# Will this change to a Trainium2 kernel pass its check?

The kernel runs 3 model parts in a row (siglip, confl, internlm) on the 8 cores of one Trainium2 chip. It is written with Tile and Bass and kept as a source tree under src/, which a build step joins into one file. The check builds it, runs it in the instruction-level simulator with the race detector on, and compares the outputs with a reference. The source before the change passes.

## The change

~~~diff
--- a/src/common/exchange.py
+++ b/src/common/exchange.py
@@ -3,7 +3,6 @@
     return nc.gpsimd.remote_dma_broadcast_einops(out, src, remote_sem=sem, local_sem=s.sent, repeat="R p f -> S p R f")
 def scatter(nc, s, out, src, sem):
     return nc.gpsimd.remote_dma_broadcast_einops(out, src, remote_sem=sem, local_sem=s.sent, rearrange="R (S i) u f -> S (R i) u f")
-def credit(nc, s, sem, *bufs):
-    i = nc.gpsimd.remote_sem_update_broadcast(sem, s.sent, release=list(bufs))
-    assert i.ins.remote_sem_inc() == ARRIVE, i.ins.remote_sem_inc()
+def prepare(nc, s):
+    nc.gpsimd.remote_sem_update_broadcast(s.hello, s.sent, release=[])
 
--- a/src/common/sems.py
+++ b/src/common/sems.py
@@ -1,12 +1,12 @@
 LOCAL = """zero up_pe up_act dn_pe dn_act dn_dve at_s at_m at_e at_r at_p at_t
-at_c at_v at_x con_pool con_dve col_act fin fin1 fin2 fin3 pw_in
+at_c at_v at_x con_pool con_dve col_dve fin fin1 fin2 fin3 pw_in
 vec_in1 vec_in2 vec_in3 qk_pe qk_dve qk_act v_pe
 v_act v_dve res_pe h1_act h1_dve vec_in cst_dve vec_pe vec_dve rot_pe rot_dve
 rot_act tab_pe tab_dve norm_in row_in glu_pe glu_act glu_dve cv_pe cv_dve cv_tr
-cv_act sent norm_in2 kt_pe kt_act il_pe il_dve il_act il_sq fold_dve il_fold
+cv_act sent kt_pe kt_act il_pe il_dve il_act il_sq fold_dve il_fold
 fold_pe fold_w fold_k hand_pe y_dve""".split()
 HALVES = ["own_pe", "own_dve", "own_act", "res_in"]
-REMOTE = ["gat0", "gat1", "sct00", "sct01", "sct10", "sct11", "conv", "yout0", "yout1", "yout2", "last", "free"]
+REMOTE = ["gat0", "gat1", "sct00", "sct01", "sct10", "sct11", "conv", "yout0", "yout1", "yout2", "last", "free", "hello"]
 class Sems:
     def __init__(self, tc):
         for n in LOCAL:
--- a/src/confl/plan.py
+++ b/src/confl/plan.py
@@ -39,12 +39,12 @@
 def norm_rows(nc, s, ins, rows):
     for i, n in enumerate(NORM):
         for j in range(2):
-            nc.gpsimd.dma_start(out=rows[2 * i + j, :], in_=ins["confl_" + ("g_", "b_")[j] + n]).then_inc(s.row_in, 16)
+            nc.sync.dma_start(out=rows[2 * i + j, :], in_=ins["confl_" + ("g_", "b_")[j] + n]).then_inc(s.row_in, 16)
 def norms(nc, a, s, rows):
     nc.sync.wait_ge(s.row_in, 160)
     for g in range(4):
         src = rows[:, 256 * g : 256 * g + 256].unsqueeze(0).broadcast_to([32, 10, 256])
-        nc.sync.dma_start(out=a["normL"][32 * g : 32 * g + 32, :, :], in_=src).then_inc(s.norm_in2, 16)
+        nc.sync.dma_start(out=a["normL"][32 * g : 32 * g + 32, :, :], in_=src).then_inc(s.norm_in, 16)
 def load_last(nc, a, stream, ins, which):
     name, k = ("f2up", 8) if which == F2UP else ("f2down", 4)
     stream.load(nc.sync, which, a[f"cw_{name}"][:, :, :], rows(ins[f"confl_w_{name}"], k))
--- a/src/confl/tables.py
+++ b/src/confl/tables.py
@@ -32,5 +32,5 @@
 def loaded(nc, s, stream):
     for i, _ in plan.ROW.values():
         nc.tensor.wait_ge(*stream.at(i))
-    nc.vector.wait_ge(s.norm_in2, 64)
+    nc.vector.wait_ge(s.norm_in, 192)
 
--- a/src/prologue.py
+++ b/src/prologue.py
@@ -1,4 +1,4 @@
-from src.common import consts, vectors
+from src.common import consts, exchange, vectors
 from src.common.exchange import ARRIVE
 from src.confl import plan as cplan
 from src.internlm import plan as iplan
@@ -11,7 +11,7 @@
     vectors.load(nc.sync, vs, a["rowS"], s.vec_in, slice(splan.FIRST))
     splan.load(nc, a, stream, ins)
     consts.make(nc, a, s)
-    qkv.clear(nc, a, s)
+    exchange.prepare(nc, s)
     cplan.vectors(vc, vt, ins)
     iplan.vectors(vc, vt, ins)
     cplan.vectors_pid(vc, ins, pid)
@@ -22,15 +22,15 @@
     nc.tensor.wait_ge(s.con_dve, 1)
     ps = a.f32(7, vs.w)
     vectors.columns(nc, a, vs, a["rowS"], ps, (s.vec_in, 16 * splan.FIRST), s.vec_pe, slice(0, 18))
-    nc.scalar.wait_ge(s.vec_pe, 1)
-    nc.scalar.copy(a["biasA"][:, :], ps[:, 0:9])
-    nc.scalar.copy(a["gainA"][:, :], ps[:, 9:18]).then_inc(s.col_act, 1)
+    nc.vector.wait_ge(s.vec_pe, 1)
+    nc.vector.tensor_copy(a["biasA"][:, :], ps[:, 0:9])
+    nc.vector.tensor_copy(a["gainA"][:, :], ps[:, 9:18]).then_inc(s.col_dve, 1)
     return pid
 def weights(nc, a, s, stream, ins, rows):
-    splan.load_rows(nc, a, s, stream, ins)
     cplan.norm_rows(nc, s, ins, rows)
     nc.sync.wait_ge(s.gat[1], ARRIVE)
     splan.load_rest(nc, a, s, stream, ins)
+    splan.load_rows(nc, a, s, stream, ins)
     cplan.load(nc, a, stream, ins)
     cplan.norms(nc, a, s, rows)
 def later(nc, a, s, stream, ins):
@@ -64,7 +64,7 @@
     iplan.values(nc, a, stream, ins, 6, 8)
 def columns(nc, a, s, vs, vt, vc):
     ps = a.f32(7, vs.w)
-    nc.tensor.wait_ge(s.col_act, 1)
+    nc.tensor.wait_ge(s.col_dve, 1)
     vectors.columns(nc, a, vs, a["rowS"], ps, (s.vec_in1, 16 * (len(vs.loads) - splan.FIRST)), s.vec_pe, slice(18, None))
     vectors.keep(nc, ps, a["vecS"][:, 0 : vs.w], (s.vec_pe, 2), s.vec_dve)
     for i, (vec, row, sem, out) in enumerate(((vt, "rowT", s.vec_in3, "taps"), (vc, "rowC", s.vec_in2, "vecC"))):
--- a/src/schedule.py
+++ b/src/schedule.py
@@ -175,7 +175,7 @@
         nc.scalar.wait_ge(s.yout2, 16 * 4)
         nc.scalar.wait_ge(s.il_dve, 13)
         nc.scalar.nop().then_inc(s.fin3, 1)
-        nc.gpsimd.wait_ge(s.sent, 16 * (24 + 14 + 16 + 4 + 4))
+        nc.gpsimd.wait_ge(s.sent, 16 * (1 + 24 + 14 + 16 + 4 + 4))
         nc.gpsimd.wait_ge(s.last, 16 * 4)
         nc.gpsimd.nop().then_inc(s.fin2, 1)
     for i in (0, 2, 1):
--- a/src/siglip/plan.py
+++ b/src/siglip/plan.py
@@ -15,13 +15,13 @@
 def load(nc, a, stream, ins):
     g = lambda n: ins[f"siglip_{n}"]
     for i, n in enumerate(("w_q", "w_k", "w_v")):
-        stream.load(nc.sync, WQ + i, a["sw_qkv"][:, i, :, :], rows(g(n), 9))
+        stream.load(nc.scalar, WQ + i, a["sw_qkv"][:, i, :, :], rows(g(n), 9))
 def load_rows(nc, a, s, stream, ins):
     g = lambda n: ins[f"siglip_{n}"]
     for i, n in ((BO, "b_o"), (BD, "b_down")):
         stream.load(nc.sync, i, a["brow"][:, i - BO, :], g(n).rearrange("(g w) -> g w", g=4))
     for i, n in enumerate(("g_m", "b_m")):
-        spread(nc.gpsimd, a["normS"][:, i, :], g(n), s.norm_in)
+        spread(nc.sync, a["normS"][:, i, :], g(n), s.norm_in)
 def load_rest(nc, a, s, stream, ins):
     g = lambda n: ins[f"siglip_{n}"]
     put = lambda i, out, in_: stream.load(nc.sync, i, out, in_)
--- a/src/siglip/qkv.py
+++ b/src/siglip/qkv.py
@@ -7,14 +7,13 @@
 ACT = mybir.ActivationFunctionType
 BANKS = (4, 7, 5, 6)
 def clear(nc, a, s):
-    nc.gpsimd.wait_ge(s.con_pool, 1)
     for n in ("sw_o", "qT", "kT", "mixT"):
         x = nc.gpsimd.memset(a[n][64:128, :, :], 0.0)
     x.then_inc(s.zero, 1)
 FOLD = 3
 def fold(nc, a, s, stream, part):
     t, w, ps, bias = nc.tensor, a["sw_qkv"], a.f32(FOLD, 6), a["biasA"]
-    t.wait_ge(s.col_act, 1)
+    t.wait_ge(s.col_dve, 1)
     t.wait_ge(*stream.at(plan.WQ + part))
     for hd in range(HEADS):
         out = ps[0:DH, 2 * part + hd : 2 * part + hd + 1]
@@ -22,12 +21,11 @@
             x = t.matmul(out, w[:, part, c, hd * DH : hd * DH + DH], bias[:, c : c + 1], start=c == 0, stop=c == K - 1, skip_group_check=True)
     part == 2 and x.then_inc(s.fold_pe, 1)
 def scale(nc, a, s, stream, i):
-    nc.vector.wait_ge(s.col_act, 1)
     nc.vector.wait_ge(*stream.at(plan.WQ + i))
     gain = a["gainA"][:, :].unsqueeze(2).broadcast_to([128, K, QKV])
     nc.vector.tensor_tensor(a["sg_qkv"][:, i, :, :], a["sw_qkv"][:, i, :, :], gain, ALU.mult).then_inc(s.fold_w, 1)
 def scale_k(nc, a, s, stream):
-    nc.scalar.wait_ge(s.col_act, 1)
+    nc.scalar.wait_ge(s.col_dve, 1)
     nc.scalar.wait_ge(*stream.at(plan.WK))
     for c in range(K):
         x = nc.scalar.activation(a["sg_qkv"][:, 1, c, :], a["sw_qkv"][:, 1, c, :], ACT.Copy, scale=a["gainA"][:, c : c + 1])
--- a/src/siglip/start.py
+++ b/src/siglip/start.py
@@ -11,6 +11,7 @@
         entry.settle(nc, a, s, h)
         own.launch(nc, a, s, h, -1, W, h == 0)
         qkv.scale(nc, a, s, stream, 2 * h)
+    qkv.clear(nc, a, s)
     qkv.scale_k(nc, a, s, stream)
     for part in range(3):
         qkv.fold(nc, a, s, stream, part)
~~~

## Review

The diff merges norm_in2 into norm_in, replaces col_act with col_dve, drops qkv.clear's wait on con_pool, moves qkv.clear and adds a hello semaphore. The question from those hunks: which lines of src/ increment or wait on norm_in, norm_in2, row_in, col_act, con_pool, con_dve, zero and vec_pe, and who calls exchange.credit?

~~~text
$ grep -rnE 'norm_in|row_in|col_act|con_pool|con_dve|s\.zero|s\.vec_pe|credit|s\.free|s\.sent|fold_w|qkv\.clear|"norm[SL]"' src
src/prologue.py:14:    qkv.clear(nc, a, s)
src/prologue.py:22:    nc.tensor.wait_ge(s.con_dve, 1)
src/prologue.py:24:    vectors.columns(nc, a, vs, a["rowS"], ps, (s.vec_in, 16 * splan.FIRST), s.vec_pe, slice(0, 18))
src/prologue.py:25:    nc.scalar.wait_ge(s.vec_pe, 1)
src/prologue.py:27:    nc.scalar.copy(a["gainA"][:, :], ps[:, 9:18]).then_inc(s.col_act, 1)
src/prologue.py:38:    nc.sync.wait_ge(s.vec_pe, 4)
src/prologue.py:67:    nc.tensor.wait_ge(s.col_act, 1)
src/prologue.py:68:    vectors.columns(nc, a, vs, a["rowS"], ps, (s.vec_in1, 16 * (len(vs.loads) - splan.FIRST)), s.vec_pe, slice(18, None))
src/prologue.py:69:    vectors.keep(nc, ps, a["vecS"][:, 0 : vs.w], (s.vec_pe, 2), s.vec_dve)
src/prologue.py:72:        vectors.columns(nc, a, vec, a[row], ps, (sem, 16 * len(vec.loads)), s.vec_pe)
src/prologue.py:73:        vectors.keep(nc, ps, a[out][:, 0 : vec.w], (s.vec_pe, 3 + i), s.vec_dve)
src/schedule.py:43:    cqkv.clear(nc, a, s)
src/schedule.py:178:        nc.gpsimd.wait_ge(s.sent, 16 * (24 + 14 + 16 + 4 + 4))
src/internlm/mix.py:34:    sem, rounds = ((s.sct[1][0], 7), (s.sct[1][1], 7), (s.conv, 2), (s.free, 1))[n]
src/common/outputs.py:6:        nc.gpsimd.remote_dma_broadcast_einops(out, part, remote_sem=sem, local_sem=s.sent, repeat="R u i w -> S R u i w")
src/common/outputs.py:9:    nc.gpsimd.remote_dma_broadcast_einops(every, part, remote_sem=sem, local_sem=s.sent, repeat="R q i w -> S (R i) q w")
src/common/consts.py:9:    p.affine_select(ident[:, :], ident[:, :], [[-1, 128]], ALU.is_equal, 0.0, base=0, channel_multiplier=1).then_inc(s.con_pool, 1)
src/common/consts.py:12:    v.wait_ge(s.con_pool, 1)
src/common/consts.py:28:    v.tensor_scalar(a["selgh"][:, :], selg[:, :], 0.5, None, ALU.mult).then_inc(s.con_dve, 1)
src/common/plan.py:44:    yield chain(86272, 94464, ("normS", BF, 128, 2, 288), ("normL", BF, 128, 10, 256))
src/common/exchange.py:3:    return nc.gpsimd.remote_dma_broadcast_einops(out, src, remote_sem=sem, local_sem=s.sent, repeat="R p f -> S p R f")
src/common/exchange.py:5:    return nc.gpsimd.remote_dma_broadcast_einops(out, src, remote_sem=sem, local_sem=s.sent, rearrange="R (S i) u f -> S (R i) u f")
src/common/exchange.py:6:def credit(nc, s, sem, *bufs):
src/common/exchange.py:7:    i = nc.gpsimd.remote_sem_update_broadcast(sem, s.sent, release=list(bufs))
src/common/sems.py:2:at_c at_v at_x con_pool con_dve col_act fin fin1 fin2 fin3 pw_in
src/common/sems.py:5:rot_act tab_pe tab_dve norm_in row_in glu_pe glu_act glu_dve cv_pe cv_dve cv_tr
src/common/sems.py:6:cv_act sent norm_in2 kt_pe kt_act il_pe il_dve il_act il_sq fold_dve il_fold
src/common/sems.py:7:fold_pe fold_w fold_k hand_pe y_dve""".split()
src/confl/chain.py:24:    return a["normL"][:, 2 * n, :], a["normL"][:, 2 * n + 1, :]
src/confl/tables.py:35:    nc.vector.wait_ge(s.norm_in2, 64)
src/confl/plan.py:42:            nc.gpsimd.dma_start(out=rows[2 * i + j, :], in_=ins["confl_" + ("g_", "b_")[j] + n]).then_inc(s.row_in, 16)
src/confl/plan.py:44:    nc.sync.wait_ge(s.row_in, 160)
src/confl/plan.py:47:        nc.sync.dma_start(out=a["normL"][32 * g : 32 * g + 32, :, :], in_=src).then_inc(s.norm_in2, 16)
src/siglip/chain.py:9:    own.normalize(nc, a, s, h, 0, W, EPS, a["normS"][:, 0, :], a["normS"][:, 1, :])
src/siglip/attn.py:13:    nc.vector.wait_ge(s.norm_in, 128)
src/siglip/plan.py:24:        spread(nc.gpsimd, a["normS"][:, i, :], g(n), s.norm_in)
src/siglip/plan.py:31:    nc.sync.wait_ge(s.zero, 1)
src/siglip/qkv.py:10:    nc.gpsimd.wait_ge(s.con_pool, 1)
src/siglip/qkv.py:13:    x.then_inc(s.zero, 1)
src/siglip/qkv.py:17:    t.wait_ge(s.col_act, 1)
(46 lines in all)
~~~

The grep showed norm_in written by src/siglip/plan.py:24 and waited at 128 in src/siglip/attn.py:13, norm_in2 at 64 in src/confl/tables.py:35, s.zero awaited by nc.sync at src/siglip/plan.py:31, and no caller of credit. Following the moved load_rows and clear: in what order does src/prologue.py issue the loads and clear, and what sits at line 38?

~~~text
$ cat -n src/prologue.py | sed -n '1,75p'
1	from src.common import consts, vectors
2	from src.common.exchange import ARRIVE
3	from src.confl import plan as cplan
4	from src.internlm import plan as iplan
5	from src.siglip import entry, qkv
6	from src.siglip import plan as splan
7	def first(nc, a, s, stream, ins, vs, vc, vt):
8	    pid = nc.scalar.partition_id()
9	    entry.load(nc, a, s, ins, pid)
10	    splan.vectors(vs, ins)
11	    vectors.load(nc.sync, vs, a["rowS"], s.vec_in, slice(splan.FIRST))
12	    splan.load(nc, a, stream, ins)
13	    consts.make(nc, a, s)
14	    qkv.clear(nc, a, s)
15	    cplan.vectors(vc, vt, ins)
16	    iplan.vectors(vc, vt, ins)
17	    cplan.vectors_pid(vc, ins, pid)
18	    vectors.load(nc.sync, vs, a["rowS"], s.vec_in1, slice(splan.FIRST, None))
19	    vectors.load(nc.sync, vt, a["rowT"], s.vec_in3)
20	    vectors.load(nc.sync, vc, a["rowC"], s.vec_in2, slice(-cplan.PIDS))
21	    vectors.load(nc.scalar, vc, a["rowC"], s.vec_in2, slice(-cplan.PIDS, None))
22	    nc.tensor.wait_ge(s.con_dve, 1)
23	    ps = a.f32(7, vs.w)
24	    vectors.columns(nc, a, vs, a["rowS"], ps, (s.vec_in, 16 * splan.FIRST), s.vec_pe, slice(0, 18))
25	    nc.scalar.wait_ge(s.vec_pe, 1)
26	    nc.scalar.copy(a["biasA"][:, :], ps[:, 0:9])
27	    nc.scalar.copy(a["gainA"][:, :], ps[:, 9:18]).then_inc(s.col_act, 1)
28	    return pid
29	def weights(nc, a, s, stream, ins, rows):
30	    splan.load_rows(nc, a, s, stream, ins)
31	    cplan.norm_rows(nc, s, ins, rows)
32	    nc.sync.wait_ge(s.gat[1], ARRIVE)
33	    splan.load_rest(nc, a, s, stream, ins)
34	    cplan.load(nc, a, stream, ins)
35	    cplan.norms(nc, a, s, rows)
36	def later(nc, a, s, stream, ins):
37	    wait = lambda sem, n: nc.sync.wait_ge(sem, ARRIVE * n)
38	    nc.sync.wait_ge(s.vec_pe, 4)
39	    wait(s.gat[1], 2)
40	    iplan.keys(nc, a, stream, ins, range(1))
41	    wait(s.sct[0][1], 2)
42	    iplan.keys(nc, a, stream, ins, range(1, 4))
43	    wait(s.sct[1][1], 2)
44	    iplan.values(nc, a, stream, ins, 0, 2)
45	    wait(s.sct[0][1], 3)
46	    iplan.keys(nc, a, stream, ins, range(4, 6))
47	    wait(s.sct[1][1], 3)
48	    iplan.values(nc, a, stream, ins, 2, 3)
49	    iplan.keys(nc, a, stream, ins, range(6, 7))
50	    wait(s.gat[1], 4)
51	    iplan.values(nc, a, stream, ins, 4, 6)
52	    cplan.load_last(nc, a, stream, ins, cplan.F2UP)
53	    wait(s.sct[1][1], 4)
54	    cplan.load_last(nc, a, stream, ins, cplan.F2DOWN)
55	    wait(s.gat[1], 5)
56	    iplan.weights(nc, a, stream, ins, range(1))
57	    iplan.keys(nc, a, stream, ins, range(7, 8))
58	    wait(s.conv, 1)
59	    iplan.weights(nc, a, stream, ins, range(1, 3))
60	    wait(s.sct[1][1], 5)
61	    iplan.last(nc, a, stream, ins)
62	    wait(s.sct[1][1], 6)
63	    iplan.values(nc, a, stream, ins, 3, 4)
64	    iplan.values(nc, a, stream, ins, 6, 8)
65	def columns(nc, a, s, vs, vt, vc):
66	    ps = a.f32(7, vs.w)
67	    nc.tensor.wait_ge(s.col_act, 1)
68	    vectors.columns(nc, a, vs, a["rowS"], ps, (s.vec_in1, 16 * (len(vs.loads) - splan.FIRST)), s.vec_pe, slice(18, None))
69	    vectors.keep(nc, ps, a["vecS"][:, 0 : vs.w], (s.vec_pe, 2), s.vec_dve)
70	    for i, (vec, row, sem, out) in enumerate(((vt, "rowT", s.vec_in3, "taps"), (vc, "rowC", s.vec_in2, "vecC"))):
71	        ps = a.f32((2, 4)[i], vec.w)
72	        vectors.columns(nc, a, vec, a[row], ps, (sem, 16 * len(vec.loads)), s.vec_pe)
73	        vectors.keep(nc, ps, a[out][:, 0 : vec.w], (s.vec_pe, 3 + i), s.vec_dve)
74	    for eng in (nc.scalar, nc.vector, nc.tensor):
75	        eng.wait_ge(s.vec_dve, 3)
~~~

prologue.py showed clear right after consts.make, load_rows ahead of the gat wait, and nc.sync at line 38 waiting for vec_pe 4. Following vectors.columns, vectors.load and vectors.keep from lines 11 to 73: what do the lines of src/common/vectors.py wait on and which engine runs each?

~~~text
$ grep -rnE . src/common/vectors.py
1:class Vectors:
2:    def __init__(self):
3:        self.n, self.w, self.col, self.loads, self.cuts = 0, 0, {}, [], []
4:    def add(self, name, ap, k=1, blocks=1, starts=(0,)):
5:        n = ap.shape[0]
6:        self.col[name] = self.w
7:        self.loads.append((self.n, n, ap))
8:        for b in range(blocks):
9:            m = n // blocks
10:            for c in range(k):
11:                self.cuts += [(self.w, self.n + b * m + c, m // k, k, p) for p in starts]
12:                self.w += 1
13:        self.n += n
14:def load(eng, vec, row, sem, part=slice(None)):
15:    for lo, n, ap in vec.loads[part]:
16:        eng.dma_start(out=row[:, lo : lo + n], in_=ap.rearrange("(r n) -> r n", r=1)).then_inc(sem, 16)
17:def columns(nc, a, vec, row, ps, loaded, sem, part=slice(None)):
18:    t, one = nc.tensor, a["ident"][0:1, 0:1]
19:    if not part.start:
20:        t.matmul(ps, a["ident"][:, :], a["sel"][:, 0, 16:17].broadcast_to([128, vec.w]), start=True, stop=True, skip_group_check=True)
21:    t.wait_ge(*loaded)
22:    for w, lo, n, k, p in vec.cuts[part]:
23:        x = t.matmul(ps[p : p + n, w : w + 1], row[:, lo : lo + (n - 1) * k + 1 : k], one, start=True, stop=True, skip_group_check=True)
24:    x.then_inc(sem, 1)
25:def keep(nc, ps, out, ready, sem):
26:    nc.vector.wait_ge(*ready)
27:    nc.vector.tensor_copy(out, ps).then_inc(sem, 1)
28:def spread(eng, out, ap, sem):
29:    W = out.shape[1]
30:    for g in range(4):
31:        row = ap[g * W : g * W + W].rearrange("(r w) -> r w", r=1)
32:        eng.dma_start(out=out[32 * g : 32 * g + 32, :], in_=row.broadcast_to([32, W])).then_inc(sem, 16)
~~~

vectors.py lines 28 to 32 showed that spread issues four DMAs of 16 increments each, so both normS rows give 2 x 4 x 16 = 128. norm_in would also take four normL DMAs of 16. Following the wait at src/siglip/attn.py:13: where does the wait stand?

~~~text
$ cat -n src/siglip/attn.py | sed -n '1,60p'
1	from src.common import attention, mlp
2	from src.siglip import chain, plan
3	from src.siglip.config import D, DH
4	def run(nc, a, s, stream):
5	    q = lambda hd, t: a["qT"][:, hd, t * 128 : t * 128 + 128]
6	    k = lambda hd: a["kT"][:, hd, :]
7	    v = lambda c, hd: a["V"][:, c, hd * DH : hd * DH + DH]
8	    mix = lambda hd, h: a["mixT"][0:DH, hd, h * 256 : h * 256 + 256]
9	    for sem in (s.qk_dve, s.qk_act, s.v_act, s.v_dve):
10	        nc.tensor.wait_ge(sem, 2)
11	    for load in (plan.BO, plan.BD):
12	        nc.tensor.wait_ge(*stream.at(load))
13	    nc.vector.wait_ge(s.norm_in, 128)
14	    half0 = project(nc, a, s, stream, 0)
15	    attention.run(nc, a, s, 0, q, k, v, mix, lambda hd: a["qkvb"][0:DH, 4 + hd : 5 + hd], DH, 0, 5, {8: half0[0:3], 9: half0[3:6]})
16	    mlp.down(project(nc, a, s, stream, 1), {})
17	    chain.collect(nc, a, s, 0)
18	def project(nc, a, s, stream, h):
19	    lhs = lambda m, u: a["mixT"][:, m, h * 256 + u * 128 : h * 256 + u * 128 + 128]
20	    ready = [(s.at_x, 2 * h + 1), (s.at_x, 2 * h + 2)]
21	    return mlp.steps(nc, a, s, h, (6 * h, 2 * h, 4 * h), D, lhs, [128, 128], a["sw_o"], ready, stream.at(plan.WO), (1, 2, 4, 5))
~~~

From the wait at src/siglip/attn.py:13 and the moved clear in src/siglip/start.py: how does start.py order its calls, and what stands around the hunk there that ends with qkv.scale_k and qkv.fold?

~~~text
$ grep -rnE . src/siglip/start.py
1:from src.common import own
2:from src.common.warm import warm
3:from src.siglip import entry, qkv
4:from src.siglip.config import W
5:def run(nc, a, s, stream, cols, finish):
6:    for h in range(2):
7:        entry.statistics(nc, a, s, h)
8:    for h in range(2):
9:        own.average(nc, a, s, h, -1)
10:    for h in range(2):
11:        entry.settle(nc, a, s, h)
12:        own.launch(nc, a, s, h, -1, W, h == 0)
13:        qkv.scale(nc, a, s, stream, 2 * h)
14:    qkv.scale_k(nc, a, s, stream)
15:    for part in range(3):
16:        qkv.fold(nc, a, s, stream, part)
17:    finish()
18:    entry.residual(nc, a)
19:    qkv.biases(nc, a, s, cols)
20:    warm(nc, a, 4, 2)
21:    for h in range(2):
22:        qkv.keys(nc, a, s, h)
23:        qkv.order(nc, a, s, h)
24:    qkv.keep(nc, a, s)
25:    qkv.values(nc, a, s)
~~~

attn.py lines 9 to 13 showed PE waiting for BO and BD and DVE for norm_in 128; start.py showed clear moving behind both own.launch calls. Hazards named: norm_in met by normL DMAs, sw_o, qT, kT and mixT now zeroed later, rows loaded from another queue, WQ on another queue. From normS at src/common/plan.py:44: where do these tiles lie, and who shares their bytes?

~~~text
$ cat -n src/common/plan.py | sed -n '1,80p'
1	from concourse import mybir
2	BF, F = mybir.dt.bfloat16, mybir.dt.float32
3	SLAB = 208896
4	def chain(o, end, *items):
5	    out = {}
6	    for name, dtype, *shape in items:
7	        n = 4 if dtype == F else 2
8	        for s in shape[1:]:
9	            n *= s
10	        out[name] = (o, shape, dtype)
11	        o += -(-n // 32) * 32
12	    assert o <= end, (items[0][0], o, end)
13	    return out
14	def constants():
15	    yield chain(0, 2176, ("ident", BF, 128, 128), ("sel", BF, 128, 2, 32), ("gsum", F, 128, 128), ("selg", BF, 4, 128),
16	                ("perm", BF, 128, 128), ("fold", F, 128, 32), ("ident32", F, 128, 128), ("junk", F, 128, 8), ("ones", F, 128, 1))
17	    yield chain(2176, 11072, ("biasA", BF, 128, 9), ("gainA", F, 128, 9), ("vecS", F, 128, 64),
18	                ("vecC", F, 128, 64), ("taps", F, 128, 17), ("brow", BF, 4, 8, 288), ("qkvb", F, 128, 6))
19	def owner():
20	    both = lambda name, dtype, n: ((name + "0", dtype, 128, n), (name + "1", dtype, 128, n))
21	    yield chain(11072, 22528, ("xown", F, 128, 2, 288), *both("xn", BF, 288), *both("tmp", F, 288),
22	                *both("hsend", BF, 288), ("st", F, 128, 2, 6), ("mv", F, 128, 2, 2), ("tot", F, 128, 2, 4), ("nw", F, 128, 2, 2, 4),
23	                *both("y0_", BF, 288), *both("y1_", BF, 256), ("y2", BF, 128, 256),
24	                ("selh", BF, 128, 2, 32), ("selgh", BF, 4, 128))
25	def exchange():
26	    both = lambda name, *shape: ((name + "0", BF, *shape), (name + "1", BF, *shape))
27	    yield chain(22528, 55296, *both("hall", 128, 8, 288), *both("part", 128, 2, 1152), *both("recv", 128, 2, 1152), *both("hid", 128, 5, 256))
28	    yield chain(50176, 55296, ("y2all", BF, 128, 8, 256))
29	    yield chain(31744, 40960, ("h1", BF, 128, 9, 512))
30	    yield chain(50176, 55296, ("x64", BF, 64, 1152))
31	def scratch():
32	    yield chain(55296, 67776, ("qT", BF, 128, 2, 512), ("kT", BF, 128, 2, 512), ("V", BF, 128, 4, 144), ("P", BF, 128, 3, 512),
33	                ("PT", BF, 128, 2, 512), ("mixT", BF, 128, 2, 512), ("sm", F, 128, 4, 4))
34	    yield chain(55296, 67776, ("rowS", BF, 1, 5632))
35	    yield chain(67776, 86272, ("cs", BF, 128, 2, 4, 32), ("cexp", BF, 128, 8, 128), ("cosT", BF, 128, 512), ("sinT", BF, 128, 512),
36	                ("swap", BF, 128, 128), ("diag", BF, 128, 15, 128), ("uT", BF, 128, 526), ("qraw", BF, 128, 512), ("kraw", BF, 128, 512),
37	                ("vraw", BF, 128, 2, 256), ("rt", F, 128, 2, 256), ("sig", F, 128, 2, 256), ("cst", F, 128, 4, 6), ("cmv", F, 128, 4, 2),
38	                ("csq", F, 128, 2, 4), ("ctot", F, 128, 2, 4), ("cstall", F, 128, 8, 8), ("cn", BF, 128, 4, 128))
39	    yield chain(68288, 70336, ("inverse", BF, 128, 3, 128))
40	    yield chain(67776, 86272, ("it1", F, 128, 256), ("it2", F, 128, 128), ("rot", F, 128, 128), ("prod", F, 128, 256), ("vT", BF, 128, 128),
41	                ("vN", BF, 128, 128), ("qI", BF, 128, 128, 2), ("sT", F, 128, 256), ("im", F, 128, 4), ("isum", F, 128, 8),
42	                ("iP", F, 128, 2, 128), ("iPb", BF, 128, 2, 128), ("idiag", BF, 128, 2, 128), ("iPT", BF, 128, 128, 2), ("mixI", BF, 128, 256))
43	def weights():
44	    yield chain(86272, 94464, ("normS", BF, 128, 2, 288), ("normL", BF, 128, 10, 256))
45	    yield chain(94880, 128480, ("sw_qkv", BF, 128, 3, 9, 144), ("sw_o", BF, 128, 2, 1152), ("sw_up", BF, 128, 9, 538), ("sw_down", BF, 128, 5, 1152))
46	    yield chain(94464, 102656, ("v0", BF, 128, 32, 128))
47	    yield chain(102656, 110848, ("v1", BF, 128, 32, 128))
48	    yield chain(112096, 128480, ("v2", BF, 128, 32, 128), ("v3", BF, 128, 32, 128))
49	    yield chain(128480, 175584, ("cw_f1up", BF, 128, 8, 512), ("cw_f1down", BF, 128, 4, 1024), ("cw_qkv", BF, 128, 3, 8, 128), ("cw_o", BF, 128, 1, 1024),
50	                ("cw_pw1", BF, 128, 2, 8, 128), ("cw_pw2", BF, 128, 1, 1024), ("cw_f2up", BF, 128, 8, 512), ("cw_f2down", BF, 128, 4, 1024))
51	    yield chain(128480, 144864, ("iw_qkv", BF, 128, 16, 512))
52	    yield chain(144864, 153056, ("iw_o", BF, 128, 2, 2048))
53	    yield chain(175584, SLAB, ("kTc", BF, 128, 128, 128))
54	    yield chain(191968, 208352, ("rowT", BF, 1, 2048), ("sg_qkv", BF, 128, 3, 9, 144))
55	    yield chain(175584, 191968, ("rowC", BF, 1, 4096))
56	def tables():
57	    for part in (constants, owner, exchange, scratch, weights):
58	        yield from part()
~~~

Following cqkv.clear at src/schedule.py:43: do the lines around it emit weights and the start of siglip?

~~~text
$ cat -n src/schedule.py | sed -n '1,80p'
1	from concourse import mybir
2	from src import prologue
3	from src.common import outputs, own, plan, vectors
4	from src.common.arena import Arena
5	from src.common.sems import Sems
6	from src.common.stream import Stream
7	from src.common.warm import table, warm
8	from src.confl import attn, chain, conv, ff, tables
9	from src.confl import plan as cplan
10	from src.confl import qkv as cqkv
11	from src.internlm import keys, mix, scores, spread
12	from src.internlm import qkv as iqkv
13	from src.siglip import attn as sattn
14	from src.siglip import chain as schain
15	from src.siglip import ff as sff
16	from src.siglip import start
17	ACT = mybir.ActivationFunctionType
18	BF = mybir.dt.bfloat16
19	def blocks(nc, a, s, stream, ins, pid, vs, vc, vt, full):
20	    S, C = (lambda n: a["vecS"][:, vs.col[n] :]), (lambda n: a["vecC"][:, vc.col[n] :])
21	    C1 = lambda n: C(n)[:, 0:1]
22	    key = lambda c: keys.chunk(nc, a, s, stream, c, (4, 7))
23	    got = lambda h, k, factor, seeded=False: chain.collect(nc, a, s, h, k, factor, seeded)
24	    take = lambda h: chain.handover(nc, a, s, h, 1, 288)
25	    go = lambda h, k, n: chain.settle(nc, a, s, h, k, n)
26	    out = lambda h, k: own.launch(nc, a, s, h, k, 256)
27	    keep = lambda h, k: own.save(nc, a, s, h, k, 256)
28	    sattn.run(nc, a, s, stream)
29	    table(nc, a, ACT.Gelu_apprx_tanh, 0)
30	    warm(nc, a, 5, 4)
31	    schain.settle(nc, a, s, 0)
32	    own.launch(nc, a, s, 0, 0, 288)
33	    cplan.load_gated(nc, a, s, ins, pid)
34	    schain.collect(nc, a, s, 1)
35	    warm(nc, a, 4, 4)
36	    schain.settle(nc, a, s, 1)
37	    own.launch(nc, a, s, 1, 0, 288)
38	    warm(nc, a, 7, 4)
39	    up_bias = a["vecS"][:, vs.col["b_up"] : vs.col["b_up"] + 4], S("b_up_t")
40	    sff.up(nc, a, s, stream, 0, up_bias, {})
41	    tables.loaded(nc, s, stream)
42	    tables.expand(nc, a, s, stream, a["taps"])
43	    cqkv.clear(nc, a, s)
44	    sff.down(nc, a, s, stream, 0, {})
45	    sff.up(nc, a, s, stream, 1, up_bias, {3: lambda: take(0), 4: lambda: go(0, 1, 0)})
46	    sff.down(nc, a, s, stream, 1, {1: lambda: out(0, 1)})
47	    table(nc, a, ACT.Silu, 1)
48	    tables.turn(nc, a, s)
49	    warm(nc, a, 3, 4)
50	    up1 = lambda h, hooks: ff.up(nc, a, s, stream, h, "f1", 10 + 4 * h, 3, C("b_f1up"), cplan.F1UP, hooks)
51	    down1 = lambda h, hooks: ff.down(nc, a, s, stream, h, "f1", 10 + 4 * h, (24 + 4 * h, 16 + 4 * h, 8), cplan.F1DOWN, hooks)
52	    up1(0, {2: lambda: take(1), 3: lambda: go(1, 1, 0)})
53	    down1(0, {0: lambda: out(1, 1)})
54	    nc.tensor.wait_ge(s.tab_dve, 3)
55	    key(0)
56	    nc.tensor.wait_ge(s.up_act, 14)
57	    warm(nc, a, 4, 0)
58	    up1(1, {2: lambda: got(0, 2, 0.5), 3: lambda: go(0, 2, 1)})
59	    own.launch(nc, a, s, 0, 2, 256, False)
60	    down1(1, {})
61	    own.seed(nc, a, s, 1, 2, 256)
62	    nc.tensor.wait_ge(s.kt_act, 2)
63	    warm(nc, a, 5, 4)
64	    cqkv.project(nc, a, s, stream, 0, 4, (24, 8), C1, {0: lambda: got(1, 2, 0.5, True), 1: lambda: go(1, 2, 1)})
65	    out(1, 2)
66	    cqkv.rotate(nc, a, s, 0)
67	    warm(nc, a, 12, 5)
68	    cqkv.project(nc, a, s, stream, 1, 4, (24, 8), C1)
69	    table(nc, a, ACT.Exp, 2)
70	    cqkv.rotate(nc, a, s, 1)
71	    keep(1, 2)
72	    for h in range(2):
73	        outputs.send(nc, s, full[0], a[f"y0_{h}"][:, :], h, s.yout0)
74	    attn.run(nc, a, s, stream, 8, 4, (32, 24, 8), 3)
75	    table(nc, a, ACT.Sigmoid, 3)
76	    go(0, 3, 2)
77	    out(0, 3)
78	    key(1)
79	    keep(0, 3)
80	    got(1, 3, 1.0, True)
~~~

plan.py showed rowS over the qT to mixT bytes on partition 0, normS and normL in one chain, and lines 1 to 80 of schedule.py showed the import of start, but neither its call nor the caller of weights. The clear hunk zeroes partitions 64 to 127. Following src/siglip/qkv.py from that hunk: which engines write qT and kT, on which partitions, behind which waits?

~~~text
$ cat -n src/siglip/qkv.py | sed -n '1,80p'
1	from concourse import mybir
2	from src.common import tokens
3	from src.common.exchange import ARRIVE
4	from src.siglip import plan
5	from src.siglip.config import DH, HEADS, K, QKV, SCALE
6	ALU = mybir.AluOpType
7	ACT = mybir.ActivationFunctionType
8	BANKS = (4, 7, 5, 6)
9	def clear(nc, a, s):
10	    nc.gpsimd.wait_ge(s.con_pool, 1)
11	    for n in ("sw_o", "qT", "kT", "mixT"):
12	        x = nc.gpsimd.memset(a[n][64:128, :, :], 0.0)
13	    x.then_inc(s.zero, 1)
14	FOLD = 3
15	def fold(nc, a, s, stream, part):
16	    t, w, ps, bias = nc.tensor, a["sw_qkv"], a.f32(FOLD, 6), a["biasA"]
17	    t.wait_ge(s.col_act, 1)
18	    t.wait_ge(*stream.at(plan.WQ + part))
19	    for hd in range(HEADS):
20	        out = ps[0:DH, 2 * part + hd : 2 * part + hd + 1]
21	        for c in range(K):
22	            x = t.matmul(out, w[:, part, c, hd * DH : hd * DH + DH], bias[:, c : c + 1], start=c == 0, stop=c == K - 1, skip_group_check=True)
23	    part == 2 and x.then_inc(s.fold_pe, 1)
24	def scale(nc, a, s, stream, i):
25	    nc.vector.wait_ge(s.col_act, 1)
26	    nc.vector.wait_ge(*stream.at(plan.WQ + i))
27	    gain = a["gainA"][:, :].unsqueeze(2).broadcast_to([128, K, QKV])
28	    nc.vector.tensor_tensor(a["sg_qkv"][:, i, :, :], a["sw_qkv"][:, i, :, :], gain, ALU.mult).then_inc(s.fold_w, 1)
29	def scale_k(nc, a, s, stream):
30	    nc.scalar.wait_ge(s.col_act, 1)
31	    nc.scalar.wait_ge(*stream.at(plan.WK))
32	    for c in range(K):
33	        x = nc.scalar.activation(a["sg_qkv"][:, 1, c, :], a["sw_qkv"][:, 1, c, :], ACT.Copy, scale=a["gainA"][:, c : c + 1])
34	    x.then_inc(s.fold_k, 1)
35	def biases(nc, a, s, cols):
36	    nc.vector.wait_ge(s.fold_pe, 1)
37	    nc.vector.tensor_tensor(a["qkvb"][0:DH, :], a.f32(FOLD, 6)[0:DH, :], cols[0:DH, 0:6], ALU.add).then_inc(s.fold_dve, 1)
38	def keys(nc, a, s, h):
39	    t, hall, w = nc.tensor, a[f"hall{h}"], a["sg_qkv"]
40	    t.wait_ge(s.gat[h], ARRIVE)
41	    for g in range(4):
42	        i, hd = g // 2, g % 2
43	        t.wait_ge(*((s.fold_w, 1), (s.fold_k, 1))[i])
44	        if g == 3 and h == 0:
45	            t.wait_ge(s.own_dve[1], 2)
46	        ps = a.f32(BANKS[g])[0:DH, h * 256 : h * 256 + 256]
47	        for c in range(K):
48	            x = t.matmul(ps, w[:, i, c, hd * DH : hd * DH + DH], tokens.half(hall, c), start=c == 0, stop=c == K - 1, skip_group_check=True)
49	        x.then_inc(s.qk_pe, 1)
50	def keep(nc, a, s):
51	    nc.vector.wait_ge(s.fold_dve, 1)
52	    for eng in (nc.vector, nc.scalar, nc.tensor):
53	        eng.wait_ge(s.zero, 1)
54	    for g in range(4):
55	        i, hd = g // 2, g % 2
56	        ps, b = a.f32(BANKS[g])[0:DH, :], a["qkvb"][0:DH, g : g + 1]
57	        if i:
58	            nc.scalar.wait_ge(s.fold_dve, 1)
59	            nc.scalar.wait_ge(s.qk_pe, 5 + g)
60	            nc.scalar.activation(a["kT"][0:DH, hd, :], ps, ACT.Identity, bias=b).then_inc(s.qk_act, 1)
61	        else:
62	            nc.vector.wait_ge(s.qk_pe, 5 + g)
63	            nc.vector.tensor_scalar(a["qT"][0:DH, hd, :], ps, b, SCALE, ALU.add, ALU.mult).then_inc(s.qk_dve, 1)
64	def order(nc, a, s, h):
65	    eng, sem = ((nc.scalar, s.h1_act), (nc.vector, s.h1_dve))[h]
66	    out = a["h1"][:, :, h * 256 : h * 256 + 256].rearrange("p c (u r i) -> p c u r i", u=2, r=8)
67	    src = a[f"hall{h}"][:, :, :].rearrange("p r (c u i) -> p c u r i", u=2, i=16)
68	    eng.wait_ge(s.gat[h], ARRIVE)
69	    (eng.tensor_copy if h else eng.copy)(out, src).then_inc(sem, 1)
70	def values(nc, a, s):
71	    t, h1, w = nc.tensor, a["h1"], a["sg_qkv"]
72	    t.wait_ge(s.fold_w, 2)
73	    t.wait_ge(s.fold_dve, 1)
74	    for u in range(4):
75	        ps = a.f32((u + 2) % 4, QKV)
76	        u % 2 or t.wait_ge(s.h1_dve if u else s.h1_act, 1)
77	        for c in range(K):
78	            x = t.matmul(ps, h1[:, c, u * 128 : u * 128 + 128], w[:, 2, c, :], start=c == 0, stop=c == K - 1)
79	        x.then_inc(s.v_pe, 1)
80	        eng, sem = ((nc.scalar, s.v_act), (nc.vector, s.v_dve))[u % 2]
~~~

qkv.py line 53 showed that DVE, ACT and PE wait for s.zero before qT and kT are written on 0:DH, so the late clear stays ordered there. Open from the norm_in hunks: the 128 wait can be met by normL increments. What do the docs say about completion order of DMAs on one queue, and about shared semaphores?

~~~text
$ grep -rnE '[Ss]emaphore race|same queue|one queue|out of order|FIFO|in.order|completion order|race detector|different increments|remote_sem_update_broadcast|remote_sem_inc' docs
(library or docs, not printed)
~~~

WQ, WK and WV moving to nc.scalar and BO and BD moving behind load_rest raise the same matter of shared semaphores for the stream. Following stream.load and stream.at from the siglip/plan.py hunk, in src/common/stream.py: how are the semaphores and the counts assigned to loads?

~~~text
$ grep -rnE . src/common/stream.py
1:RING = 16
2:class Stream:
3:    def __init__(self, tc):
4:        self.ring, self.place = [tc.alloc_semaphore(f"load{i}") for i in range(RING)], {}
5:    def at(self, key):
6:        i = self.place[key]
7:        return self.ring[i % RING], 16 * (i // RING + 1)
8:    def load(self, eng, key, out, in_):
9:        assert key not in self.place, key
10:        i = self.place[key] = len(self.place)
11:        if i >= RING:
12:            eng.wait_ge(self.ring[i % RING], 16 * (i // RING))
13:        eng.dma_start(out=out, in_=in_).then_inc(self.ring[i % RING], 16)
~~~

The docs grep pointed to docs/trainium-docs/engines/05-dma-engines.md line 97 on queues and completion order; stream.py showed one ring of 16 semaphores by load index, each reuse waiting for its predecessor whatever the engine. For norm_in at 128 the question is: do DMAs issued on one queue complete in order, and may they share a semaphore?

~~~text
$ cat -n docs/trainium-docs/engines/05-dma-engines.md | sed -n '95,150p'
(library or docs, not printed)
~~~

The DMA page, lines 131 and 145 to 150, said data descriptors may finish out of order, increments come per SDMA engine, and for an HWDGE DMA on fewer than 16 engines the issuing sequencer writes the rest of the 16 at once. So partial normL counts could stand in for normS at 128. Open also: hello's sent count. What do the libraries say of shared DMA semaphores and remote_sem_update_broadcast?

~~~text
$ grep -rnE 'def remote_sem_update_broadcast|def remote_sem_inc|[Ss]emaphore race|same (DMA |HWDGE )?(queue|ring)|other increments|different increments|ambiguous.*(sem|wait)|wait.*(more than one|several) (inc|DMA)' lib/concourse
(library or docs, not printed)
~~~

The library grep listed remote_sem_update_broadcast at tile.py:1256 and bass_core_rust.pyi:332, but did not show its sent increment nor the race rule for shared semaphores, so both stay open. What does the check report for a norm_in wait at 128 that twelve DMAs of 16 can now reach?

## Verdict

1. norm_in2 is merged into norm_in. Before, eight normS DMAs (vectors.py:28-32, two rows of four) gave 8 x 16 = 128, exactly what attn.py:13 awaits; four normL DMAs had norm_in2, awaited at 64 in tables.py:35.
2. Now twelve DMAs give 192. The wait at 192 is complete, but DVE's wait at 128 can be met by normL increments while normS is unfinished. Both sets are on nc.sync, normS first, yet plan.py:44 waits only for row_in, and norm_rows is now issued before normS, so it covers none of normS. The DMA page says that increments come per SDMA engine and that for an HWDGE DMA on fewer than 16 engines the issuing sequencer writes the rest of the 16 at once. Load order therefore likely does not order the counts. No printed line of attn.py orders normL after the wait. Stream ring waits in cplan.load were not counted, so they stay open.
3. Late clear: qkv.py:52-53 holds DVE, ACT and PE on zero before qT and kT are written; sw_o waits at plan.py:31. rowS lies on partition 0, clear on 64 to 127. Closed.
4. WQ on nc.scalar: stream.at counts by load index, and ring reuse waits whichever engine issues. Closed for counts.
5. scale loses its wait, but gainA is now written by DVE itself, earlier; same-engine ordering was not read, so it is open.
6. hello and sent + 16 were not shown; open. Step 2 weighs most: semaphore race.

Forecast: semaphore race.

## The check

~~~text
tile_stack_siglip_confl_internlm.py: 41 modules, 1490 lines
E   concourse.bass_interp.WorkerRaceCondition: Worker process crashed during simulation: 1 (exit code 1), 2 (exit code 1), 3 (exit code 1), 4 (exit code 1), 5 (exit code 1), 6 (exit code 1), 7 (exit code 1), 8 (exit code 1)
E   Worker 1 raised bass_rust.SemaphoreRace: SP (I-708) increments semaphore 145:norm_in from 128 to 144 and is not ordered after DVE (I-776)'s wait for it >= 128, which can be met by SP (I-680) (incremented it to 16), SP (I-681) (incremented it to 32), SP (I-682) (incremented it to 48), SP (I-683) (incremented it to 64), SP (I-684) (incremented it to 80), SP (I-685) (incremented it to 96), SP (I-686) (incremented it to 112), SP (I-687) (incremented it to 128) and also by SP (I-681) (incremented it to 32), SP (I-682) (incremented it to 48), SP (I-683) (incremented it to 64), SP (I-684) (incremented it to 80), SP (I-685) (incremented it to 96), SP (I-686) (incremented it to 112), SP (I-687) (incremented it to 128) and this update: on hardware the wait may pass after either.
E   (The other workers' errors are in this exception's `raised`, and on stderr.)
1 failed
~~~

## Finding the cause

The check answered with SemaphoreRace on norm_in: SP I-708 takes it from 128 to 144, not ordered after DVE I-776's wait for 128, as the verdict had weighed. The patch gives normL its own semaphore again; the question is whether the check then passes, with the hello count and the unwaited gainA read still undecided.

SemaphoreRace names norm_in. SP I-680 to I-687, the eight normS DMAs issued through spread at src/common/vectors.py:28-32, raise it to 128 in steps of 16. DVE I-776 waits for 128, which is src/siglip/attn.py:13. SP I-708, likely the first normL DMA of norms in src/confl/plan.py, raises it from 128 to 144, and nothing orders it after that wait. The wait can thus pass on normL's increments while a normS DMA is unfinished. The change to norms in src/confl/plan.py, which replaced norm_in2 by norm_in, set it off; the removal from src/common/sems.py and the 192 in src/confl/tables.py belong to the same merge.

~~~diff
--- a/src/common/sems.py
+++ b/src/common/sems.py
@@ -3,7 +3,7 @@
 vec_in1 vec_in2 vec_in3 qk_pe qk_dve qk_act v_pe
 v_act v_dve res_pe h1_act h1_dve vec_in cst_dve vec_pe vec_dve rot_pe rot_dve
 rot_act tab_pe tab_dve norm_in row_in glu_pe glu_act glu_dve cv_pe cv_dve cv_tr
-cv_act sent kt_pe kt_act il_pe il_dve il_act il_sq fold_dve il_fold
+cv_act sent norm_in2 kt_pe kt_act il_pe il_dve il_act il_sq fold_dve il_fold
 fold_pe fold_w fold_k hand_pe y_dve""".split()
 HALVES = ["own_pe", "own_dve", "own_act", "res_in"]
 REMOTE = ["gat0", "gat1", "sct00", "sct01", "sct10", "sct11", "conv", "yout0", "yout1", "yout2", "last", "free", "hello"]
--- a/src/confl/plan.py
+++ b/src/confl/plan.py
@@ -44,7 +44,7 @@
     nc.sync.wait_ge(s.row_in, 160)
     for g in range(4):
         src = rows[:, 256 * g : 256 * g + 256].unsqueeze(0).broadcast_to([32, 10, 256])
-        nc.sync.dma_start(out=a["normL"][32 * g : 32 * g + 32, :, :], in_=src).then_inc(s.norm_in, 16)
+        nc.sync.dma_start(out=a["normL"][32 * g : 32 * g + 32, :, :], in_=src).then_inc(s.norm_in2, 16)
 def load_last(nc, a, stream, ins, which):
     name, k = ("f2up", 8) if which == F2UP else ("f2down", 4)
     stream.load(nc.sync, which, a[f"cw_{name}"][:, :, :], rows(ins[f"confl_w_{name}"], k))
--- a/src/confl/tables.py
+++ b/src/confl/tables.py
@@ -32,5 +32,5 @@
 def loaded(nc, s, stream):
     for i, _ in plan.ROW.values():
         nc.tensor.wait_ge(*stream.at(i))
-    nc.vector.wait_ge(s.norm_in, 192)
+    nc.vector.wait_ge(s.norm_in2, 64)
 
~~~

The norm_in race should be gone: eight DMAs alone reach 128 and four alone reach 64 on norm_in2. The check likely passes; if it does not, the sent count with hello or the gainA read without a wait is the likeliest next message.

~~~text
tile_stack_siglip_confl_internlm.py: 41 modules, 1490 lines
E   concourse.bass_interp.WorkerRaceCondition: Worker process crashed during simulation: 2 (exit code 1), 3 (exit code 1), 4 (exit code 1), 6 (exit code 1), 7 (exit code 1), 8 (exit code 1)
E   Worker 2 raised bass_rust.SemaphoreRace: Pool (I-3868) clears semaphore 189:hello from 16 to 0 but is not ordered after these increments of it, which may then land after it:
E     core 1 (I-239) (incremented it to 2)
E     core 0 (I-239) (incremented it to 4)
E     core 6 (I-239) (incremented it to 6)
E     core 7 (I-239) (incremented it to 8)
E     core 4 (I-239) (incremented it to 10)
E     core 3 (I-239) (incremented it to 12)
E     core 5 (I-239) (incremented it to 14)
E     core 2 (I-239) (incremented it to 16)
E   (The other workers' errors are in this exception's `raised`, and on stderr.)
1 failed
~~~

The check no longer names norm_in; it now names hello: Pool I-3868 clears it from 16, unordered after increments by cores 0 to 7, each named at I-239. Following the final sent wait at src/schedule.py:178 from the change: which engines wait there on remote semaphores before the end, and how do those waits join?

~~~text
$ cat -n src/schedule.py | sed -n '140,199p'
140	    iqkv.rotate(nc, a, s)
141	    scores.cached(nc, a, s, lambda: (own.seed(nc, a, s, 0, 5, 256), own.total(nc, a, s, 0, 5, 256)))
142	    scores.softmax(nc, a, s, lambda: own.add(nc, a, s, 0, 5, 256, 0.5))
143	    own.rows(nc, a, s, 0, own.place(a, 0, 5, 256))
144	    nc.sync.wait_ge(s.yout0, 16 * 8)
145	    nc.sync.wait_ge(s.il_pe, 8)
146	    nc.sync.nop().then_inc(s.fin, 1)
147	    nc.scalar.wait_ge(s.yout1, 16 * 4)
148	    nc.scalar.nop().then_inc(s.fin1, 1)
149	    own.average(nc, a, s, 0, 5)
150	    chain.final(nc, a, s, 0, 5)
151	def run(tc, ins, outs):
152	    nc = tc.nc
153	    ins = {n: t[(slice(None),) * len(t.shape)] for n, t in ins.items()}
154	    a = Arena(nc, plan.SLAB)
155	    for table in plan.tables():
156	        a.place(table)
157	    s, stream = Sems(tc), Stream(tc)
158	    vs, vc, vt = vectors.Vectors(), vectors.Vectors(), vectors.Vectors()
159	    rows = (outs[0], outs[1][0:256, :], outs[1][256:512, :])
160	    full = [nc.dram_tensor(f"full{i}", list(o.shape), BF) for i, o in enumerate(rows)]
161	    norms = nc.dram_tensor("norms", [10, 1024], BF)
162	    done = {(s.fin, 1): [full[0][:, :]], (s.fin1, 1): [full[2][:, :]], (s.fin3, 1): [full[1][:, :]], (s.fin2, 1): a.listed(None, range(8)) + [norms[:, :]]}
163	    with tc.tile_critical(name="layers", done=done):
164	        pid = prologue.first(nc, a, s, stream, ins, vs, vc, vt)
165	        start.run(nc, a, s, stream, a["vecS"][:, vs.col["b_q"] :], lambda: prologue.columns(nc, a, s, vs, vt, vc))
166	        prologue.weights(nc, a, s, stream, ins, norms[:, :])
167	        prologue.later(nc, a, s, stream, ins)
168	        blocks(nc, a, s, stream, ins, pid, vs, vc, vt, full)
169	        tail(nc, a, s, full)
170	        mix.values(nc, a, s, stream)
171	        mix.project(nc, a, s, stream)
172	        nc.gpsimd.wait_ge(s.y_dve, 4)
173	        outputs.send(nc, s, full[1], a["y1_0"][:, :], 0, s.yout2)
174	        mix.collect(nc, a, s)
175	        nc.scalar.wait_ge(s.yout2, 16 * 4)
176	        nc.scalar.wait_ge(s.il_dve, 13)
177	        nc.scalar.nop().then_inc(s.fin3, 1)
178	        nc.gpsimd.wait_ge(s.sent, 16 * (1 + 24 + 14 + 16 + 4 + 4))
179	        nc.gpsimd.wait_ge(s.last, 16 * 4)
180	        nc.gpsimd.nop().then_inc(s.fin2, 1)
181	    for i in (0, 2, 1):
182	        outputs.store(nc.sync, rows[i], full[i])
183	    nc.sync.dma_start(out=outs[2][:, :], in_=a["y2all"][:, :, :].rearrange("p q w -> p (q w)"))
~~~

The clear of hello is at the end of the run. Following hello from the diff and ARRIVE from exchange.py: which lines of src/ name hello, ARRIVE's value, or the clearing and freeing of semaphores?

~~~text
$ grep -rnE 'hello|ARRIVE =|REMOTE|clear_sem|sem_clear|free_sem|alloc_semaphore|prepare' src
src/prologue.py:14:    exchange.prepare(nc, s)
src/common/stream.py:4:        self.ring, self.place = [tc.alloc_semaphore(f"load{i}") for i in range(RING)], {}
src/common/exchange.py:1:ARRIVE = 16
src/common/exchange.py:6:def prepare(nc, s):
src/common/exchange.py:7:    nc.gpsimd.remote_sem_update_broadcast(s.hello, s.sent, release=[])
src/common/sems.py:9:REMOTE = ["gat0", "gat1", "sct00", "sct01", "sct10", "sct11", "conv", "yout0", "yout1", "yout2", "last", "free", "hello"]
src/common/sems.py:13:            setattr(self, n, tc.alloc_semaphore(n))
src/common/sems.py:15:            setattr(self, n, [tc.alloc_semaphore(f"{n}{h}") for h in range(2)])
src/common/sems.py:16:        for n in REMOTE:
src/common/sems.py:17:            setattr(self, n, tc.alloc_semaphore(n, fresh=True))
~~~

Lines 178 to 180 showed nc.gpsimd waiting for sent and last before fin2, and the grep showed hello in prepare and the REMOTE list, with no wait_ge on it. The patch adds that wait next to the one for last; the question is whether the final clear is then ordered and the check passes.

SemaphoreRace names hello: Pool I-3868 clears it from 16 to 0, and the increments from cores 0 to 7, 2 each, 8 x 2 = 16, are not ordered before that clear. prepare in src/common/exchange.py:7 sends them, and src/prologue.py:14 calls it; src/common/sems.py:9 lists hello. A grep over src/ shows no wait on hello. src/schedule.py:178 waits for sent, which concerns this core's own sends, and line 179 for last, another semaphore; neither orders the arrivals of hello from the other cores before the clear. The change set this off by adding prepare and the hello entry with a larger sent count but no wait for hello.

~~~diff
--- a/src/schedule.py
+++ b/src/schedule.py
@@ -176,6 +176,7 @@
         nc.scalar.wait_ge(s.il_dve, 13)
         nc.scalar.nop().then_inc(s.fin3, 1)
         nc.gpsimd.wait_ge(s.sent, 16 * (1 + 24 + 14 + 16 + 4 + 4))
+        nc.gpsimd.wait_ge(s.hello, 16)
         nc.gpsimd.wait_ge(s.last, 16 * 4)
         nc.gpsimd.nop().then_inc(s.fin2, 1)
     for i in (0, 2, 1):
~~~

The clear of hello should now follow its 16 increments, since nc.gpsimd waits for 16 before fin2, and the message should go. The check likely passes; the gainA read without a wait is the remaining doubt.

~~~text
tile_stack_siglip_confl_internlm.py: 41 modules, 1491 lines
Relative error of output 0 in the simulator: 3.646e-03
Relative error of output 1 in the simulator: 4.963e-03
Relative error of output 2 in the simulator: 6.477e-03
1 passed
~~~

The fix was run again with one part left out at a time (lines of the changed kernel):
- src/common/sems.py:6: needed; without it: E   AttributeError: 'common_sems__Sems' object has no attribute 'norm_in2'. Did you mean: 'norm_in'?
- src/confl/plan.py:47: needed; without it: E   concourse.bass_interp.WorkerRaceCondition: Worker process crashed during simulation: 1 (exit code 1), 2 (exit code 1), 3 (exit code 1), 4 (exit code 1), 5 (exit code 1), 6 (exit code 1), 7 (exit c
- src/confl/tables.py:35: needed; without it: E   concourse.bass_interp.DeadlockException: Deadlock detected!
- src/schedule.py:179: needed; without it: E   concourse.bass_interp.WorkerRaceCondition: Worker process crashed during simulation: 1 (exit code 1), 2 (exit code 1), 3 (exit code 1), 4 (exit code 1), 5 (exit code 1), 6 (exit code 1), 7 (exit c

## Why

The change let normL's four DMAs in src/confl/plan.py raise norm_in, on which DVE in src/siglip/attn.py:13 awaits the 128 of normS's eight DMAs. SP's step from 128 to 144 was not ordered after that wait: SemaphoreRace. With norm_in2 restored, the next run no longer named norm_in but reported SemaphoreRace on hello: Pool's clear was not ordered after eight increments of 2. With a wait for 16 added in src/schedule.py, the check passed.

The first patch slipped in its remaining doubts, hello's sent count and the gainA read: both stayed unchanged in the passing run, while nothing had waited for hello's arrivals.

In these runs, normL's increments on norm_in, unordered after the wait meant for normS, and hello's unawaited arrivals before its clear failed; separate norm_in and norm_in2, and a wait for all 16 where hello existed, held.

Read before the verdict: src/prologue.py:1-75, src/siglip/attn.py:1-60, src/common/plan.py:1-80, src/schedule.py:1-80, src/siglip/qkv.py:1-80, docs/trainium-docs/engines/05-dma-engines.md:95-150.
